# Will this change to a Trainium2 kernel pass its check?

The kernel runs 3 model parts in a row (vith, minicpm2, bitnet) on the 8 cores of one Trainium2 chip. It is written with Tile and Bass and kept as a source tree under src/, which a build step joins into one file. The check builds it, runs it in the instruction-level simulator with the race detector on, and compares the outputs with a reference. The source before the change passes.

## The change

~~~diff
--- a/src/bitnet/attention.py
+++ b/src/bitnet/attention.py
@@ -31,7 +31,7 @@
     for at, heads, b in pairs():
         nc.tensor.matmul(cols[:, heads, b], lhsT=kT[:, at, :], rhs=q[:, heads, b], start=True, stop=True)
     new = k.scratch((P, c.HEADS, SEQ), F32, "row32", 3)
-    nc.gpsimd.tensor_mul(by_group(new[:]), by_group(q), grouped(k.buf("b_turned")[:, c.HEADS :, :]))
+    nc.vector.tensor_mul(by_group(new[:]), by_group(q), grouped(k.buf("b_turned")[:, c.HEADS :, :]))
     flat = k.scratch((PAST, c.HEADS, SEQ), F32, "row32", 3)
     nc.vector.tensor_copy(flat[:], cols)
     rows = k.bank("sc", (HALF, 2, PAST + 1))
--- a/src/bitnet/ffn.py
+++ b/src/bitnet/ffn.py
@@ -28,14 +28,14 @@
     for n, f, r in factor:
         nc.vector.tensor_mul(hid[:n, f, :], a[:n, f, :], rise[:n, f, :])
 def send(k):
-    moves, every = [], box(k, "B1", CORES, c.FF_TILES, c.T)
+    moves, every = [], box(k, "A0", CORES, c.FF_TILES, c.T)
     for n, f in parts():
         flat = lambda t: t.rearrange("p f t -> p (f t)")
         out = every[:n, :, f, :].rearrange("p r f t -> p r (f t)")
         moves.append(gather(out, flat(k.buf("b_hid")[:n, f, :]), "R p f -> S p R f"))
     k.wire.send(*moves)
 def down(k):
-    hid, w, acc = box(k, "B1", CORES, c.FF_TILES, c.T), k.buf("b_wd"), k.bank("mm", (c.T, Q_OWN))
+    hid, w, acc = box(k, "A0", CORES, c.FF_TILES, c.T), k.buf("b_wd"), k.bank("mm", (c.T, Q_OWN))
     pairs = [(hid[:n, r, f, :], w[:n, r, f, :]) for f, (_, n) in enumerate(tiles()) for r in range(CORES)]
     accumulate(k.nc, acc, pairs)
     k.nc.vector.tensor_add(k.buf("b_y2")[:], acc, k.buf("b_x1")[:])
--- a/src/bitnet/plan.py
+++ b/src/bitnet/plan.py
@@ -22,8 +22,8 @@
     a.buf("b_wqkv", (P, c.TILES, Q_OWN + 2 * KV_OWN), BF16, "m_qkvA", "b_qkv")
     a.buf("b_wo", (P, c.TILES, Q_OWN), BF16, "m_ffnA2", "b_out")
     a.buf("b_wg", (P, c.TILES, FF_OWN), BF16, "m_ffnA2", "b_ffn")
-    a.buf("b_wu", (P, c.TILES, FF_OWN), BF16, "m_ffnB2", "b_ffn", over="m_wgu")
-    a.buf("b_wd", (c.FF_P, CORES, c.FF_TILES, Q_OWN), BF16, "m_ffnB", "end")
+    a.buf("b_wu", (P, c.TILES, FF_OWN), BF16, "m_ffnB2", "b_ffn", over="v_hidden")
+    a.buf("b_wd", (c.FF_P, CORES, c.FF_TILES, Q_OWN), BF16, "m_ffnB2", "end")
     a.buf("b_rope", (P, P), BF16, "start", "b_attn")
     a.buf("b_gm", (c.T, Q_OWN), BF16, "start", "b_out")
     a.buf("b_rms", (P, c.T), F32, "b_out", "b_ffn")
--- a/src/common/arena.py
+++ b/src/common/arena.py
@@ -42,7 +42,7 @@
         b = self.buffers[name] = Buffer(name, tuple(shape), dtype, self.at[first], self.at[last], over)
         if over:
             base = self.buffers[over]
-            assert base.last < b.first and b.bytes <= base.bytes, name
+            assert max(base.last, base.held) < b.first and b.bytes <= base.bytes, name
             base.held = b.last
     def solve(self):
         rng, best = random.Random(1), None
--- a/src/common/matmul.py
+++ b/src/common/matmul.py
@@ -3,8 +3,8 @@
     for i, (lhsT, rhs) in enumerate(pairs):
         inst = nc.tensor.matmul(out, lhsT=lhsT, rhs=rhs, start=i == 0, stop=i == last)
     return inst
-def keep_warm(k, n, ring="sc"):
-    out = k.bank(ring, (128, 512))
+def keep_warm(k, n):
+    out = k.bank("sc", (128, 512))
     for _ in range(n):
         k.nc.tensor.matmul(out, lhsT=k.buf("ident")[:], rhs=k.buf("warm")[:], start=True, stop=True)
 def fold(nc, out, ident, parts):
--- a/src/common/softmax.py
+++ b/src/common/softmax.py
@@ -1,6 +1,5 @@
 from dataclasses import dataclass
 from src.common.dims import ACT, ALU, AX, BF16, F32, P
-from src.common.matmul import keep_warm
 @dataclass
 class Item:
     t: int
@@ -38,7 +37,6 @@
             exponentials(k, it, rows[it.t].total(it.h))
         if it := at(i - 1):
             turn(k, it)
-        keep_warm(k, 1, "mm")
         if it := at(i - 2):
             rows[it.t].mix(it, values)
             if it.h == heads - 1:
--- a/src/minicpm2/plan.py
+++ b/src/minicpm2/plan.py
@@ -22,8 +22,8 @@
     a.buf("m_wqkv", (P, c.TILES, Q + 2 * K), BF16, "v_attn", "m_qkvB")
     for half in range(2):
         a.buf(f"m_wo{half}", (P, c.TILES // 2, c.D), BF16, "v_attn", "m_ffnA")
-    a.buf("m_wgu", (P, 2, c.TILES, c.FF_TILES * c.FF_P), BF16, "v_ffnA", "m_ffnB")
-    a.buf("m_wdown", (c.FF_P, c.FF_TILES, c.D), BF16, "v_ffnB", "m_ffnB2")
+    a.buf("m_wgu", (P, 2, c.TILES, c.FF_TILES * c.FF_P), BF16, "m_qkvA", "m_ffnB", over="v_hidden")
+    a.buf("m_wdown", (c.FF_P, c.FF_TILES, c.D), BF16, "v_ffnA", "m_ffnB2")
     a.buf("m_qA", (P, c.T), BF16, "m_qkvA", "m_qkvB")
     a.buf("m_qB", (c.HD, c.T), BF16, "m_qkvA", "m_qkvB")
     a.buf("m_kk", (P, c.T), BF16, "m_qkvA", "m_qkvB")
--- a/src/schedule.py
+++ b/src/schedule.py
@@ -7,7 +7,7 @@
 from src.bitnet import qkv as b_qkv
 from src.bitnet import rope as b_rope
 from src.common import consts, vectors
-from src.common.exchange import Wire, box
+from src.common.exchange import Wire
 from src.common.groups import A, B
 from src.common.matmul import keep_warm
 from src.common.order import gpsimd_behind
@@ -55,6 +55,7 @@
     b_rope.load(k)
     b_out_proj.load_gain(k)
     stream.issue(v_plan.LOADS)
+    v_plan.load_hidden(k, stream)
     consts.make(k)
     v_norm_in.load_own_rows(k, pid)
     stats = [v_norm_in.statistics(k, t) for t in A.range]
@@ -83,24 +84,23 @@
     warm = lambda times, n: (call(keep_warm, k, n) for _ in range(times))
     v_ffn.fold_bias(k)
     run(v_out_proj.project(k, A))
-    run(weave(v_out_proj.normalize(k, A), *spread(chain(*warm(3, 4)), 1, times=3)))
+    run(weave(v_out_proj.normalize(k, A), *spread(chain(*warm(3, 2)), 1, times=3)))
     run(v_out_proj.project(k, B))
-    run(weave(v_out_proj.normalize(k, B), *spread(chain(*warm(3, 4)), 1, times=3)))
+    run(weave(v_out_proj.normalize(k, B), *spread(chain(*warm(3, 2)), 1, times=3)))
     keep_warm(k, 6)
 def vith_to_minicpm2(k, stream):
     keys = b_cache.turn_keys(k)
-    m_plan.load_hidden(k, stream)
+    stream.issue(m_plan.DOWN_LOADS)
     run(weave(v_ffn.run(k, A), *spread(keys, 3, times=7)))
-    stream.issue(m_plan.DOWN_LOADS)
     first = chain(call(v_handover.finish, k, A), m_norm_in.run(k, A))
     run(weave(v_ffn.run(k, B), *spread(keys, 1, times=8), (6, first, 0)))
-    keep_warm(k, 8)
     stream.trickle(6)
+    m_plan.load_hidden(k, stream)
     stream.issue(b_plan.LOADS[:3])
+    keep_warm(k, 4)
     run(m_qkv.heads(k, A), call(v_handover.finish, k, B), m_norm_in.run(k, B))
     run(weave(m_attention.run(k, A), (3, v_handover.rows(k, A), 0)))
 def minicpm2_to_bitnet(k, stream):
-    keep_warm(k, 6)
     b_cache.load_values(k, stream)
     run(m_qkv.heads(k, B))
     run(m_out_proj.project(k, A))
@@ -108,11 +108,10 @@
     second, loads = m_out_proj.normalize(k, B), call(stream.issue, b_plan.LOADS[3:5])
     store = chain(call(gpsimd_behind, k, k.buf("m_x1B")[:, 0, :]), call(v_handover.store, k))
     run(weave(m_ffn.run(k, A), (3, chain(m_out_proj.project(k, B), loads, store), 0), *spread(second, 4)))
-    b_plan.load_down(k, stream)
     first = chain(call(m_handover.finish, k, A), b_norm_in.run(k))
-    ffn = [(6, first, 0), (8, m_handover.turn_rows(k, A), 0), (9, call(stream.issue, b_plan.LOADS[5:]), 0)]
-    ffn += [(9, call(b_norm_in.send_rows, k), 0)]
-    run(weave(m_ffn.run(k, B), *ffn))
+    loads = chain(call(stream.issue, b_plan.LOADS[5:]), call(b_plan.load_down, k, stream))
+    ffn = [(6, first, 0), (8, m_handover.turn_rows(k, A), 0), (9, loads, 0)]
+    run(weave(m_ffn.run(k, B), *ffn, (9, call(b_norm_in.send_rows, k), 0)))
 def bitnet(k):
     b_norm_in.in_order(k)
     b_qkv.run(k)
@@ -121,20 +120,19 @@
     m_handover.store(k, A)
     b_attention.run(k)
     b_attention.send(k)
-    keep_warm(k, 8)
-    m_handover.finish(k, B)
-    run(m_handover.turn_rows(k, B))
+    keep_warm(k, 4)
     b_out_proj.project(k)
     b_out_proj.send(k)
-    keep_warm(k, 16)
+    m_handover.finish(k, B)
+    keep_warm(k, 3)
     b_out_proj.turn(k)
     b_out_proj.inverse_rms(k)
-    m_handover.send_rows(k, B)
     b_ffn.up(k)
     b_ffn.send(k)
-    keep_warm(k, 22)
-    gpsimd_behind(k, box(k, "B1", 1))
+    run(m_handover.turn_rows(k, B))
+    m_handover.send_rows(k, B)
+    keep_warm(k, 8)
+    b_ffn.down(k)
     m_handover.store(k, B)
-    b_ffn.down(k)
     b_ffn.output(k, k.outs[2])
 
--- a/src/vith/ffn.py
+++ b/src/vith/ffn.py
@@ -3,9 +3,10 @@
 from src.common.exchange import box, scatter_tiles
 from src.common.groups import by_owner
 from src.common.matmul import accumulate
+from src.vith import plan
 from src.vith.config import C as c
 def fold_bias(k):
-    nc, w, n = k.nc, k.buf("v_wup"), c.FF_TILES
+    nc, w, n = k.nc, plan.w_up(k), c.FF_TILES
     b = k.scratch((P, c.TILES), BF16, "v_bm", 1)
     nc.vector.tensor_copy(b[:], vectors.cols(k, "vith_b_m"))
     acc = k.bank("st", (P, n))
@@ -14,15 +15,16 @@
     nc.vector.tensor_add(k.buf("v_bup")[:], acc, vectors.cols(k, "vith_b_up"))
 def up(k, g):
     nc, h, hid = k.nc, box(k, f"{g.name}0", CORES, c.TILES, g.mine), k.buf(f"v_hid{g.name}")
+    w_up = plan.w_up(k)
     for f in range(c.FF_TILES):
         acc = k.bank("mm", (P, g.tokens))
         cols = slice(f * P, (f + 1) * P)
-        accumulate(nc, acc, [(k.buf("v_wup")[:, i, cols], by_owner(h, i)) for i in range(c.TILES)])
+        accumulate(nc, acc, [(w_up[:, i, cols], by_owner(h, i)) for i in range(c.TILES)])
         nc.scalar.activation(hid[:, f, :], acc, ACT.Gelu_apprx_tanh, bias=k.buf("v_bup")[:, f : f + 1])
         yield
 def run(k, g):
     part = k.buf("v_part")
     yield from up(k, g)
-    yield from down.partial(k, c, k.buf(f"v_hid{g.name}"), k.buf("v_wdown"), part)
+    yield from down.partial(k, c, k.buf(f"v_hid{g.name}"), plan.w_down(k), part)
     scatter_tiles(k, box(k, f"{g.name}1", CORES, c.TILES, g.mine), part[:])
 
--- a/src/vith/plan.py
+++ b/src/vith/plan.py
@@ -22,8 +22,6 @@
 ]
 LOADS = [
     Load("v_wo", "vith_w_o", "(p k) n -> p k n"),
-    Load("v_wup", "vith_w_up"),
-    Load("v_wdown", "vith_w_down"),
 ]
 def plan(a):
     a.buf("v_x", (P, CHUNKS, c.D), BF16, "start", "v_qkv")
@@ -37,8 +35,7 @@
     for w in ("v_wq", "v_wk", "v_wv"):
         a.buf(w, (P, c.TILES, c.COLS), BF16, "start", "v_qkv")
     a.buf("v_wo", (P, c.TILES, c.D), BF16, "start", "v_out")
-    a.buf("v_wup", (P, c.TILES, c.FF_TILES * P), BF16, "start", "v_ffnB")
-    a.buf("v_wdown", (P, c.FF_TILES, c.D), BF16, "start", "v_ffnB")
+    a.buf("v_hidden", (P, 2, c.FF_TILES * c.D), BF16, "start", "v_ffnB")
     a.buf("v_qT", (c.HD, c.HEADS, c.T), BF16, "v_qkv", "v_attn")
     a.buf("v_kT", (c.HD, c.HEADS, c.T), BF16, "v_qkv", "v_attn")
     a.buf("v_v", (P, CHUNKS, c.COLS), BF16, "v_qkv", "v_attn")
@@ -53,4 +50,11 @@
         a.buf(f"v_h2{g.name}", (P, c.TILES, n), BF16, "v_out", ffn)
         a.buf(f"v_hid{g.name}", (P, c.FF_TILES, g.tokens), BF16, ffn, ffn)
         a.buf(f"v_rows{g.name}", (n, c.D), BF16, after, "m_qkvB")
+def w_up(k):
+    return k.buf("v_hidden")[:, 0, :].rearrange("p (k n) -> p k n", k=c.TILES)
+def w_down(k):
+    return k.buf("v_hidden")[:, 1, :].rearrange("p (k n) -> p k n", k=c.FF_TILES)
+def load_hidden(k, stream):
+    pairs = ((w_up(k), "vith_w_up"), (w_down(k), "vith_w_down"))
+    stream.fill(k.buf("v_hidden"), [(w, k.ins[n].rearrange("(k p) n -> p k n", p=P)) for w, n in pairs])
 
~~~

## Review

The diff moves the hidden exchange of src/bitnet/ffn.py from box B1 to box A0 and reorders the tail of src/schedule.py. What do send, down and output in src/bitnet/ffn.py do around that hunk?

~~~text
$ cat -n src/bitnet/ffn.py | sed -n '1,50p'
1	from src.bitnet import out_proj
2	from src.bitnet.config import C as c
3	from src.bitnet.config import FF_LAST, FF_OWN, Q_OWN
4	from src.common import root
5	from src.common.dims import ALU, CORES, F32
6	from src.common.exchange import box, gather
7	from src.common.matmul import accumulate
8	def tiles():
9	    return [(f * c.FF_P, min(c.FF_P, FF_OWN - f * c.FF_P)) for f in range(c.FF_TILES)]
10	def parts():
11	    return [(c.FF_P, slice(0, c.FF_TILES - 1)), (FF_LAST, slice(c.FF_TILES - 1, c.FF_TILES))]
12	def product(k, w):
13	    nc, h, acc = k.nc, k.buf("b_h2T"), k.bank("mm", (c.FF_P, c.FF_TILES, c.T))
14	    for f, (at, n) in enumerate(tiles()):
15	        accumulate(nc, acc[:n, f, :], [(k.buf(w)[:, m, at : at + n], h[:, m, :]) for m in range(c.TILES)])
16	    return acc
17	def up(k):
18	    nc, hid = k.nc, k.buf("b_hid")
19	    a, b = (k.scratch((c.FF_P, c.FF_TILES, c.T), F32, "row32", 3) for _ in range(2))
20	    gate = product(k, "b_wg")
21	    out_proj.spread_rms(k)
22	    factor = [(n, f, k.buf("b_rms")[:n, :].unsqueeze(1).broadcast_to([n, f.stop - f.start, c.T])) for n, f in parts()]
23	    for n, f, r in factor:
24	        nc.vector.scalar_tensor_tensor(a[:n, f, :], gate[:n, f, :], 0.0, r, ALU.max, ALU.mult)
25	        nc.scalar.square(a[:n, f, :], a[:n, f, :])
26	        nc.vector.tensor_mul(a[:n, f, :], a[:n, f, :], r)
27	    rise = product(k, "b_wu")
28	    for n, f, r in factor:
29	        nc.vector.tensor_mul(hid[:n, f, :], a[:n, f, :], rise[:n, f, :])
30	def send(k):
31	    moves, every = [], box(k, "B1", CORES, c.FF_TILES, c.T)
32	    for n, f in parts():
33	        flat = lambda t: t.rearrange("p f t -> p (f t)")
34	        out = every[:n, :, f, :].rearrange("p r f t -> p r (f t)")
35	        moves.append(gather(out, flat(k.buf("b_hid")[:n, f, :]), "R p f -> S p R f"))
36	    k.wire.send(*moves)
37	def down(k):
38	    hid, w, acc = box(k, "B1", CORES, c.FF_TILES, c.T), k.buf("b_wd"), k.bank("mm", (c.T, Q_OWN))
39	    pairs = [(hid[:n, r, f, :], w[:n, r, f, :]) for f, (_, n) in enumerate(tiles()) for r in range(CORES)]
40	    accumulate(k.nc, acc, pairs)
41	    k.nc.vector.tensor_add(k.buf("b_y2")[:], acc, k.buf("b_x1")[:])
42	def output(k, out):
43	    every = box(k, "B0", CORES, Q_OWN)[: c.T]
44	    k.nc.scalar.copy(every[:, 0, :], k.buf("b_y2")[:])
45	    root.send(k, [(lambda rank: every[:, rank, :], k.buf("b_y2")[:])], own=False)
46	    k.nc.sync.dma_start(out=out[:, :], in_=every.rearrange("p r n -> p (r n)"))
~~~

The lines showed send at 30-36 gathers b_hid into the box and down at 37-41 reads it by matmul; output at 43 uses box B0. How does src/common/exchange.py, imported at line 6, place a box, wait on earlier readers of it, and count semaphores?

~~~text
$ cat -n src/common/exchange.py | sed -n '1,80p'
1	from dataclasses import dataclass
2	from src.common.dims import BF16, F32, P, WORLD
3	BOXES = {
4	    "A0": (P, 3072),
5	    "A1": (P, 3840),
6	    "B0": (P, 3072),
7	    "B1": (P, 3072),
8	    "X": (P, 320),
9	}
10	SUMS = "sums"
11	def plan(arena, first, last):
12	    for name, (p, cols) in BOXES.items():
13	        arena.buf(f"box_{name}", (p, cols), BF16, first, last)
14	    arena.buf(f"box_{SUMS}", (P, 8), F32, first, last)
15	@dataclass
16	class Move:
17	    out: object
18	    src: object
19	    how: dict
20	def gather(out, src, pattern):
21	    return Move(out, src, dict(repeat=pattern))
22	def scatter(out, src, pattern):
23	    return Move(out, src, dict(rearrange=pattern))
24	class Wire:
25	    def __init__(self, k, stack, sends, dram):
26	        self.dram = {name: k.nc.dram_tensor(name, list(shape), BF16) for name, shape in dram.items()}
27	        boxes = [k.buf(f"box_{name}")[:] for name in (*BOXES, SUMS)]
28	        whole = [t[tuple(slice(None) for _ in t.shape)] for t in self.dram.values()]
29	        self.cc = stack.enter_context(k.tc.collective(replica_groups=WORLD, shared_outs=[*boxes, *whole], sems=sends))
30	        self.sems = list(self.cc.sems)
31	    def take(self):
32	        return self.sems.pop(0)
33	    def send(self, *moves):
34	        sem, total = self.take(), 0
35	        for m in moves:
36	            total += self.cc.remote_dma_broadcast_einops(m.out, m.src, remote_sem=sem, **m.how)
37	        self.cc.wait_inc(sem, total, acquire=[m.out for m in moves])
38	def box(k, name, *dims):
39	    n, letters = 1, "abcd"[: len(dims)]
40	    for d in dims:
41	        n *= d
42	    v = k.buf(f"box_{name}")[:, :n]
43	    if len(dims) == 1:
44	        return v
45	    sizes = dict(zip(letters[:-1], dims))
46	    return v.rearrange(f"p ({' '.join(letters)}) -> p {' '.join(letters)}", **sizes)
47	def gather_tiles(k, out, src):
48	    flat = src.rearrange("p m t -> p (m t)")
49	    k.wire.send(gather(out.rearrange("p r m t -> p r (m t)"), flat, "R p f -> S p R f"))
50	def scatter_tiles(k, out, src):
51	    flat = lambda t: t.rearrange("p r m t -> p r (m t)")
52	    k.wire.send(scatter(flat(out), flat(src), "R p S f -> S p R f"))
53	def scatter_mix(k, out, src):
54	    k.wire.send(scatter(out, src, "R (S j) t n -> S (t j) R n"))
~~~

Exchange lines 33-37 show one fresh semaphore per send and an acquire of the receiver's box, with no credit from receivers; so a remote write to A0 depends on every peer being past older reads. Which calls in the whole of src/ use each box or send on the wire?

~~~text
$ grep -rnE 'box\(|wire\.send|gather_tiles\(|scatter_tiles\(|scatter_mix\(|root\.send|wire\.take|wire\.dram|remote_|wait_inc|gpsimd_behind' src
src/minicpm2/handover.py:7:    acc = down.folded(k, box(k, f"{g.name}1", CORES, c.TILES, g.mine))
src/minicpm2/norm_in.py:8:    gather_tiles(k, box(k, f"{g.name}0", CORES, c.TILES, g.mine), h)
src/minicpm2/attention.py:20:            out = box(k, f"{g.name}1", CORES, c.COLS)[: g.mine]
src/minicpm2/attention.py:21:            scatter_mix(k, out, mix[:])
src/minicpm2/ffn.py:8:    nc, h, hid = k.nc, box(k, f"{g.name}0", CORES, c.TILES, g.mine), k.buf(f"m_hid{g.name}")
src/minicpm2/ffn.py:25:    scatter_tiles(k, box(k, f"{g.name}1", CORES, c.TILES, g.mine), part[:])
src/minicpm2/out_proj.py:6:    mix = box(k, f"{g.name}1", c.D)[: g.mine]
src/minicpm2/out_proj.py:11:    gather_tiles(k, box(k, f"{g.name}0", CORES, c.TILES, g.mine), h2)
src/minicpm2/qkv.py:9:    nc, w, hg, kk = k.nc, k.buf("m_wqkv"), box(k, f"{g.name}0", CORES, c.TILES, g.mine), k.buf("m_kk")
src/minicpm2/qkv.py:22:    nc, w, hg = k.nc, k.buf("m_wqkv"), box(k, f"{g.name}0", CORES, c.TILES, g.mine)
src/schedule.py:13:from src.common.order import gpsimd_behind
src/schedule.py:109:    store = chain(call(gpsimd_behind, k, k.buf("m_x1B")[:, 0, :]), call(v_handover.store, k))
src/schedule.py:136:    gpsimd_behind(k, box(k, "B1", 1))
src/common/output.py:4:    every = k.wire.dram[name]
src/common/output.py:7:    root.send(k, [(place(t), rows[i * OWN : (i + 1) * OWN, :]) for i, t in enumerate(g.range)])
src/common/output.py:9:    root.store(k, out[g.cols, :], k.wire.dram[name][g.cols, :])
src/common/order.py:1:def gpsimd_behind(k, value):
src/common/root.py:10:    sem, cc = k.wire.take(), k.wire.cc
src/common/root.py:14:                cc.remote_dma(
src/common/root.py:15:                    out_of(rank), src, remote_sem=sem,
src/common/root.py:20:            cc.wait_inc(sem, total, acquire=[out_of(r) for r in range(1, CORES) for out_of, _ in moves])
src/common/exchange.py:36:            total += self.cc.remote_dma_broadcast_einops(m.out, m.src, remote_sem=sem, **m.how)
src/common/exchange.py:37:        self.cc.wait_inc(sem, total, acquire=[m.out for m in moves])
src/common/exchange.py:38:def box(k, name, *dims):
src/common/exchange.py:47:def gather_tiles(k, out, src):
src/common/exchange.py:49:    k.wire.send(gather(out.rearrange("p r m t -> p r (m t)"), flat, "R p f -> S p R f"))
src/common/exchange.py:50:def scatter_tiles(k, out, src):
src/common/exchange.py:52:    k.wire.send(scatter(flat(out), flat(src), "R p S f -> S p R f"))
src/common/exchange.py:53:def scatter_mix(k, out, src):
src/common/exchange.py:54:    k.wire.send(scatter(out, src, "R (S j) t n -> S (t j) R n"))
src/vith/handover.py:9:    acc = down.folded(k, box(k, f"{g.name}1", CORES, c.TILES, g.mine))
src/vith/attention.py:22:    out = box(k, f"{g.name}1", CORES, c.COLS)[: g.mine]
src/vith/attention.py:23:    scatter_mix(k, out, k.buf(f"v_mix{g.name}")[:])
src/vith/ffn.py:16:    nc, h, hid = k.nc, box(k, f"{g.name}0", CORES, c.TILES, g.mine), k.buf(f"v_hid{g.name}")
src/vith/ffn.py:27:    scatter_tiles(k, box(k, f"{g.name}1", CORES, c.TILES, g.mine), part[:])
src/vith/out_proj.py:6:    mix = box(k, f"{g.name}1", c.D)[: g.mine]
src/vith/out_proj.py:11:    gather_tiles(k, box(k, f"{g.name}0", CORES, c.TILES, g.mine), k.buf(f"v_h2{g.name}")[:])
src/bitnet/norm_in.py:13:    gather_tiles(k, box(k, "A0", CORES, c.TILES, OWN), h)
src/bitnet/norm_in.py:17:    k.wire.send(scatter(box(k, "X", Q_OWN), rows, "R j (S n) -> S (R j) n"))
src/bitnet/norm_in.py:19:    src = box(k, "A0", CORES, c.TILES, OWN)[:, :SENDERS, :, :].rearrange("p r m j -> p m r j")
(53 lines in all)
~~~

The list stops at 40 of 53 lines; it showed bitnet norm_in.py:13 and 19 on A0, and m_ handover finish on the name1 box. The rest lies under src/bitnet: who else writes or reads A0 there?

~~~text
$ grep -rnE 'box\(|wire\.send|gather_tiles\(|scatter|root\.|k\.wire|def |row32|k\.bank\(|gpsimd|b_turned' src/bitnet
src/bitnet/norm_in.py:6:from src.common.exchange import box, gather_tiles, scatter
src/bitnet/norm_in.py:7:def run(k):
src/bitnet/norm_in.py:13:    gather_tiles(k, box(k, "A0", CORES, c.TILES, OWN), h)
src/bitnet/norm_in.py:14:def send_rows(k):
src/bitnet/norm_in.py:16:    k.nc.gpsimd.tensor_copy(rows[:, d:], rows[:, : c.D - d])
src/bitnet/norm_in.py:17:    k.wire.send(scatter(box(k, "X", Q_OWN), rows, "R j (S n) -> S (R j) n"))
src/bitnet/norm_in.py:18:def in_order(k):
src/bitnet/norm_in.py:19:    src = box(k, "A0", CORES, c.TILES, OWN)[:, :SENDERS, :, :].rearrange("p r m j -> p m r j")
src/bitnet/rope.py:5:def load(k):
src/bitnet/rope.py:11:def make(k):
src/bitnet/rope.py:13:    ps = k.bank("tr", (P, 2), BF16)
src/bitnet/plan.py:18:def plan(a):
src/bitnet/plan.py:37:    a.buf("b_turned", (P, c.HEADS + KV, SEQ), BF16, "b_attn", "b_attn")
src/bitnet/plan.py:46:def load_down(k, stream):
src/bitnet/attention.py:8:def turn_heads(k):
src/bitnet/attention.py:9:    nc, cols, turned = k.nc, k.buf("b_cols"), k.buf("b_turned")
src/bitnet/attention.py:11:    ps = k.bank("tr", (P, n, SEQ), BF16)
src/bitnet/attention.py:18:    qk = k.bank("mm", (P, c.HEADS + KV, SEQ))
src/bitnet/attention.py:22:def grouped(v):
src/bitnet/attention.py:24:def by_group(v):
src/bitnet/attention.py:26:def pairs():
src/bitnet/attention.py:28:def scores(k):
src/bitnet/attention.py:29:    nc, q, kT = k.nc, k.buf("b_turned")[:, : c.HEADS, :], k.buf("b_kT")
src/bitnet/attention.py:30:    cols = k.bank("sc", (PAST, c.HEADS, SEQ))
src/bitnet/attention.py:33:    new = k.scratch((P, c.HEADS, SEQ), F32, "row32", 3)
src/bitnet/attention.py:34:    nc.gpsimd.tensor_mul(by_group(new[:]), by_group(q), grouped(k.buf("b_turned")[:, c.HEADS :, :]))
src/bitnet/attention.py:35:    flat = k.scratch((PAST, c.HEADS, SEQ), F32, "row32", 3)
src/bitnet/attention.py:37:    rows = k.bank("sc", (HALF, 2, PAST + 1))
src/bitnet/attention.py:45:def softmax(k, rows):
src/bitnet/attention.py:55:def spread(k, name, column, dtype):
src/bitnet/attention.py:58:    out = k.bank("mm", (P, 2, HALF))
src/bitnet/attention.py:64:def mix(k, p, inv):
src/bitnet/attention.py:66:    turned = k.bank("tr", (PAST, 2, HALF), BF16)
src/bitnet/attention.py:71:    acc = k.bank("ac", (c.HD, c.HEADS, SEQ))
src/bitnet/attention.py:76:    new = k.scratch((P, c.HEADS, SEQ), F32, "row32", 3)
src/bitnet/attention.py:81:def run(k):
src/bitnet/attention.py:84:def send(k):
src/bitnet/attention.py:86:    k.wire.send(gather(box(k, "A0", CORES, COLS), flat, "R p f -> S p R f"))
src/bitnet/ffn.py:8:def tiles():
src/bitnet/ffn.py:10:def parts():
(79 lines in all)
~~~

Bitnet attention.py:86 gathers heads into A0, so ffn.send now overwrites a box that out_proj likely reads. Hazards: A0 overwritten while a peer reads, B1 kept for the later finish(B), arena overlap, reload order. Which boxes do project and send of bitnet out_proj, named in schedule.py's hunk, use?

~~~text
$ cat -n src/bitnet/out_proj.py | sed -n '1,60p'
1	from src.bitnet.config import C as c
2	from src.bitnet.config import Q_OWN, SEQ
3	from src.common import norms
4	from src.common.dims import ACT, ALU, AX, BF16, CORES, F32, P
5	from src.common.exchange import SUMS, box, gather
6	from src.common.matmul import accumulate
7	def load_gain(k):
8	    k.nc.sync.dma_start(out=k.buf("b_gm")[:], in_=k.ins["bitnet_g_m"].partition_broadcast(c.T))
9	def project(k):
10	    nc, mixT, x1 = k.nc, k.buf("b_mixT"), k.buf("b_x1")
11	    src = box(k, "A0", CORES, c.HEADS, SEQ).rearrange("p r h b -> p h r b")
12	    out = mixT[:].rearrange("p h (r b) -> p h r b", b=SEQ)
13	    half = c.HEADS // 2
14	    nc.vector.tensor_copy(out[:, :half], src[:, :half])
15	    nc.scalar.copy(out[:, half:], src[:, half:])
16	    acc = k.bank("mm", (c.T, Q_OWN))
17	    accumulate(nc, acc, [(mixT[:, h, :], k.buf("b_wo")[:, h, :]) for h in range(c.HEADS)])
18	    nc.vector.tensor_add(x1[:], acc, box(k, "X", Q_OWN)[: c.T])
19	    nc.vector.tensor_mul(k.buf("b_x1h")[:], x1[:], k.buf("b_gm")[:])
20	    sq = k.scratch((c.T, Q_OWN), F32, "row32", 3)
21	    nc.scalar.activation(sq[:], x1[:], ACT.Square, accum_out=k.buf("b_ssq")[:])
22	def send(k):
23	    rows = gather(box(k, "B0", CORES, Q_OWN)[: c.T], k.buf("b_x1h")[:], "R p n -> S p R n")
24	    sums = k.buf(f"box_{SUMS}")[: c.T, :].unsqueeze(2)
25	    k.wire.send(rows, gather(sums, k.buf("b_ssq")[:], "R p n -> S p R n"))
26	def turn(k):
27	    nc, rows, cols, step = k.nc, box(k, "B0", c.D)[: c.T, :], k.buf("b_h2T"), c.TILES // 4
28	    for n, a in enumerate(range(0, c.TILES, step)):
29	        ps = k.bank("sc", (P, step, c.T), BF16)
30	        for i in range(step):
31	            nc.tensor.transpose(ps[:, i, :], rows[:, a + i :: c.TILES], k.buf("ident")[: c.T, : c.T])
32	        k.copy(cols[:, a : a + step, :], ps)
33	def inverse_rms(k):
34	    nc = k.nc
35	    total = k.scratch((c.T, 1), F32, "b_r", 1)
36	    nc.vector.tensor_reduce(total[:], k.buf(f"box_{SUMS}")[: c.T, :], AX.X, ALU.add)
37	    r = norms.inverse_root(k, total[:], c.D, c.EPS)
38	    nc.vector.tensor_scalar_mul(k.buf("b_rms_diag")[:], k.buf("ident32")[: c.T, : c.T], r)
39	def spread_rms(k):
40	    out = k.bank("st", (P, c.T))
41	    k.nc.tensor.matmul(out, lhsT=k.buf("ones32")[: c.T, :], rhs=k.buf("b_rms_diag")[:], start=True, stop=True)
42	    k.nc.scalar.copy(k.buf("b_rms")[:], out)
~~~

Bitnet out_proj.py:11-19 copies A0 into b_mixT, and b_x1h, which send at 23 gathers, depends on both copies; b_hid depends on turn's B0 read, so A0 is ordered. schedule.py moves m_handover.send_rows and store: how do root.send and root.store, at src/common/root.py, wait and queue?

~~~text
$ cat -n src/common/root.py | sed -n '1,45p'
1	from concourse import mybir
2	from concourse.replica_groups import get_cc_xor_peer_info
3	from src.common.dims import CORES
4	NODE = 128
5	def arms(k):
6	    for arm in k.tc.SwitchCoreId([mybir.EngineType.Pool], n=NODE):
7	        rank = arm.logical % CORES
8	        yield rank, get_cc_xor_peer_info(arm.logical, rank)
9	def send(k, moves, own=True):
10	    sem, cc = k.wire.take(), k.wire.cc
11	    for rank, peer in arms(k):
12	        if rank:
13	            for out_of, src in moves:
14	                cc.remote_dma(
15	                    out_of(rank), src, remote_sem=sem,
16	                    pid=peer.peer_pid, routing_id=peer.peer_routing_id, dma_engine_mask=peer.peer_dma_mask,
17	                )
18	        else:
19	            total = sum(bin(get_cc_xor_peer_info(r, r).peer_dma_mask).count("1") for r in range(1, CORES)) * len(moves)
20	            cc.wait_inc(sem, total, acquire=[out_of(r) for r in range(1, CORES) for out_of, _ in moves])
21	            for out_of, src in moves if own else ():
22	                k.nc.gpsimd.dma_start(out=out_of(0), in_=src)
23	def store(k, out, buffer):
24	    for rank, _ in arms(k):
25	        if rank == 0:
26	            k.nc.gpsimd.dma_start(out=out, in_=buffer)
~~~

Root.py:6 and 11-22 put the remote sends and the root's wait_inc call in the arms of a switch on Pool; the moved send_rows follows ffn.send on every core, so hid moves precede it. Now the memory hazard: does src/common/arena.py place m_wgu and b_wu over v_hidden at its address and hold the region?

~~~text
$ cat -n src/common/arena.py | sed -n '1,80p'
1	import random
2	from dataclasses import dataclass
3	from src.common.dims import P, size
4	LIMIT = 188 * 1024
5	GRAIN = 64
6	ORDERS = 600
7	@dataclass
8	class Buffer:
9	    name: str
10	    shape: tuple
11	    dtype: object
12	    first: int
13	    last: int
14	    over: str = ""
15	    offset: int = -1
16	    held: int = -1
17	    @property
18	    def bytes(self):
19	        n = size(self.dtype)
20	        for d in self.shape[1:]:
21	            n *= d
22	        return -(-n // GRAIN) * GRAIN
23	    def meets(self, other):
24	        return self.first <= max(other.last, other.held) and other.first <= max(self.last, self.held)
25	def fit(order):
26	    done, offsets = [], {}
27	    for b in order:
28	        at = 0
29	        for o in sorted((o for o in done if o.meets(b)), key=lambda o: offsets[o.name]):
30	            if offsets[o.name] - at >= b.bytes:
31	                break
32	            at = max(at, offsets[o.name] + o.bytes)
33	        offsets[b.name] = at
34	        done.append(b)
35	    return offsets
36	class Arena:
37	    def __init__(self, stages):
38	        self.at = {s: i for i, s in enumerate(stages)}
39	        self.buffers, self.tiles, self.pool = {}, {}, None
40	    def buf(self, name, shape, dtype, first, last, over=""):
41	        assert name not in self.buffers and shape[0] <= P, name
42	        b = self.buffers[name] = Buffer(name, tuple(shape), dtype, self.at[first], self.at[last], over)
43	        if over:
44	            base = self.buffers[over]
45	            assert base.last < b.first and b.bytes <= base.bytes, name
46	            base.held = b.last
47	    def solve(self):
48	        rng, best = random.Random(1), None
49	        for n in range(ORDERS):
50	            noise = {b.name: 1 + (0.6 * rng.random() if n else 0) for b in self.buffers.values()}
51	            order = sorted((b for b in self.buffers.values() if not b.over), key=lambda b: (-b.bytes * noise[b.name], b.first, b.name))
52	            offsets = fit(order)
53	            peak = max(offsets[b.name] + b.bytes for b in order)
54	            if best is None or peak < best[0]:
55	                best = (peak, offsets)
56	            if peak <= LIMIT:
57	                break
58	        self.peak = best[0]
59	        assert self.peak <= LIMIT, f"SBUF plan needs {self.peak} bytes"
60	        for b in self.buffers.values():
61	            b.offset = best[1][b.over or b.name]
62	    def open(self, pool):
63	        self.pool = pool
64	    def tile(self, name):
65	        if name not in self.tiles:
66	            b = self.buffers[name]
67	            self.tiles[name] = self.pool.tile(list(b.shape), b.dtype, name=name, tag=name, offset=b.offset)
68	        return self.tiles[name]
~~~

Arena.py:42-46 and 60-61 put each over-buffer at its base's offset and hold the base; solve admits the plan up to 188 KiB. Which sizes apply to v_hidden and m_wgu, and where are stream.fill, issue and trickle defined?

~~~text
$ grep -rnE 'def (fill|issue|trickle|load_hidden|load_down|keep_warm|finish|turn_rows|send_rows|store)|class |^ +(FF|FF_P|FF_TILES|D|TILES|T|HEADS|HD|COLS)\b.*=|^(FF_OWN|FF_LAST|Q_OWN|OWN|STAGES)|C = |m_ffnB2|load_(hidden|down)|LOADS|stream\.(fill|issue|trickle)' src
src/minicpm2/handover.py:6:def finish(k, g):
src/minicpm2/handover.py:9:def turn_rows(k, g):
src/minicpm2/handover.py:11:def send_rows(k, g):
src/minicpm2/handover.py:13:def store(k, g):
src/minicpm2/config.py:2:C = Layer("minicpm2", T=512, D=1536, HEADS=3, HD=64, FF_P=120, FF_TILES=4, EPS=1e-6, SCALE=0.125, Y_SCALE=0.194)
src/minicpm2/plan.py:10:LOADS = [
src/minicpm2/plan.py:15:DOWN_LOADS = [Load("m_wdown", "minicpm2_w_down", p=c.FF_P)]
src/minicpm2/plan.py:26:    a.buf("m_wdown", (c.FF_P, c.FF_TILES, c.D), BF16, "v_ffnB", "m_ffnB2")
src/minicpm2/plan.py:46:    stream.fill(tile, [(tile[:], src)])
src/minicpm2/plan.py:47:def load_hidden(k, stream):
src/minicpm2/plan.py:50:    stream.fill(tile, copies)
src/schedule.py:35:    "m_qkvA", "m_qkvB", "m_ffnA", "m_ffnA2", "m_ffnB", "m_ffnB2", "b_qkv", "b_attn", "b_out", "b_ffn", "end",
src/schedule.py:51:    stream.issue(v_plan.QKV_LOADS)
src/schedule.py:57:    stream.issue(v_plan.LOADS)
src/schedule.py:78:    stream.issue(m_plan.LOADS)
src/schedule.py:79:    stream.trickle(3)
src/schedule.py:92:    m_plan.load_hidden(k, stream)
src/schedule.py:94:    stream.issue(m_plan.DOWN_LOADS)
src/schedule.py:98:    stream.trickle(6)
src/schedule.py:99:    stream.issue(b_plan.LOADS[:3])
src/schedule.py:108:    second, loads = m_out_proj.normalize(k, B), call(stream.issue, b_plan.LOADS[3:5])
src/schedule.py:111:    b_plan.load_down(k, stream)
src/schedule.py:113:    ffn = [(6, first, 0), (8, m_handover.turn_rows(k, A), 0), (9, call(stream.issue, b_plan.LOADS[5:]), 0)]
src/common/output.py:3:def send_rows(k, rows, g, name):
src/common/output.py:8:def store_rows(k, out, g, name):
src/common/layer.py:3:class Layer:
src/common/arena.py:8:class Buffer:
src/common/arena.py:36:class Arena:
src/common/groups.py:4:class Group:
src/common/dims.py:11:OWN = 16
src/common/banks.py:11:class Banks:
src/common/stream.py:7:class Load:
src/common/stream.py:13:class Stream:
src/common/stream.py:18:    def trickle(self, depth):
src/common/stream.py:20:    def fill(self, tile, copies):
src/common/stream.py:32:    def issue(self, loads):
src/common/root.py:23:def store(k, out, buffer):
src/common/matmul.py:6:def keep_warm(k, n, ring="sc"):
src/common/exchange.py:16:class Move:
src/common/exchange.py:24:class Wire:
(62 lines in all)
~~~

The grep put Stream in src/common/stream.py at lines 13-32 and printed minicpm2's D 1536, FF_TILES 4, FF_P 120, so m_wgu takes 2*12*480*2 = 23040 bytes; vith's sizes did not show. Which queue and wait do fill, issue and trickle use, now that m_wgu reloads v_hidden's bytes?

~~~text
$ cat -n src/common/stream.py | sed -n '1,60p'
1	from dataclasses import dataclass
2	from src.common.dims import P, size
3	RING = 8
4	FULL = (RING, 512 * 1024)
5	TRICKLE = 128 * 1024
6	@dataclass
7	class Load:
8	    buf: str
9	    src: str
10	    layout: str = "(k p) n -> p k n"
11	    p: int = P
12	    cols: tuple = ()
13	class Stream:
14	    def __init__(self, k):
15	        self.k, self.n, self.at = k, 0, 0
16	        self.depth, self.piece = FULL
17	        self.sems = [k.tc.alloc_semaphore(f"stream{i}") for i in range(RING)]
18	    def trickle(self, depth):
19	        self.depth, self.piece, self.at = depth, TRICKLE, 0
20	    def fill(self, tile, copies):
21	        sync, self.n = self.k.nc.sync, self.n + 1
22	        pieces = [p for dst, src in copies for p in split(dst, src, self.piece)]
23	        sems = [self.sems[(self.at + i) % self.depth] for i in range(min(self.depth, len(pieces)))]
24	        self.at += len(pieces)
25	        done = {(s, 16 * len(range(j, len(pieces), self.depth))): [tile[:]] for j, s in enumerate(sems)}
26	        with self.k.tc.tile_critical(name=f"load{self.n}", done=done):
27	            for i, (dst, src) in enumerate(pieces):
28	                sem, turn = sems[i % self.depth], i // self.depth
29	                if turn:
30	                    sync.wait_ge(sem, 16 * turn)
31	                sync.dma_start(out=dst, in_=src).then_inc(sem, 16)
32	    def issue(self, loads):
33	        for buf in dict.fromkeys(load.buf for load in loads):
34	            tile, copies = self.k.buf(buf), []
35	            for load in (x for x in loads if x.buf == buf):
36	                src = self.k.ins[load.src].rearrange(load.layout, p=load.p)
37	                a, b = load.cols or (0, src.shape[2])
38	                copies.append((tile[: load.p, :, a:b], src))
39	            self.fill(tile, copies)
40	def split(dst, src, most):
41	    total = size(dst.dtype)
42	    for d in dst.shape:
43	        total *= d
44	    k, n = dst.shape[1], -(-total // most)
45	    step = max(1, k // n)
46	    return [(dst[:, i : min(i + step, k)], src[:, i : min(i + step, k)]) for i in range(0, k, step)]
47	def burst(k, name, tile, copies, engine):
48	    sem = k.tc.alloc_semaphore(name)
49	    with k.tc.tile_critical(name=name, done={(sem, 16 * len(copies)): [tile[:]]}):
50	        for dst, src in copies:
51	            engine.dma_start(out=dst, in_=src).then_inc(sem, 16)
~~~

Stream.py:25-31 tie each load to its tile through tile_critical; m_wgu's load comes after all of v_ffn.run(B). What is open is b_wd, now from m_ffnB2 and loaded at step 9 of m_ffn.run(B): which m_ buffers of src/minicpm2/plan.py end at m_ffnB though that run still uses them?

~~~text
$ cat -n src/minicpm2/plan.py | sed -n '8,52p'
8	SHARDS["minicpm2_w_down"] = (ALL, None)
9	VECTORS = [("minicpm2_g_a", c.TILES, P), ("minicpm2_g_m", c.TILES, P)]
10	LOADS = [
11	    Load("m_wqkv", "minicpm2_w_q", cols=(0, Q)),
12	    Load("m_wqkv", "minicpm2_w_k", cols=(Q, Q + K)),
13	    Load("m_wqkv", "minicpm2_w_v", cols=(Q + K, Q + 2 * K)),
14	]
15	DOWN_LOADS = [Load("m_wdown", "minicpm2_w_down", p=c.FF_P)]
16	PHASES = {"A": ("v_ffnB", "m_qkvA", "m_qkvB", "m_ffnA", "m_ffnB"), "B": ("m_qkvA", "m_qkvB", "m_ffnA", "m_ffnB", "b_qkv")}
17	def plan(a):
18	    a.buf("m_cs_rows", (P, 2, CHUNKS, TURNED), BF16, "start", "v_attn")
19	    a.buf("m_cs", (P, 2, 2, c.T), BF16, "start", "m_qkvB")
20	    a.buf("m_perm", (P, P), BF16, "start", "m_qkvB")
21	    a.buf("m_sign", (P, 3), F32, "start", "v_attn")
22	    a.buf("m_wqkv", (P, c.TILES, Q + 2 * K), BF16, "v_attn", "m_qkvB")
23	    for half in range(2):
24	        a.buf(f"m_wo{half}", (P, c.TILES // 2, c.D), BF16, "v_attn", "m_ffnA")
25	    a.buf("m_wgu", (P, 2, c.TILES, c.FF_TILES * c.FF_P), BF16, "v_ffnA", "m_ffnB")
26	    a.buf("m_wdown", (c.FF_P, c.FF_TILES, c.D), BF16, "v_ffnB", "m_ffnB2")
27	    a.buf("m_qA", (P, c.T), BF16, "m_qkvA", "m_qkvB")
28	    a.buf("m_qB", (c.HD, c.T), BF16, "m_qkvA", "m_qkvB")
29	    a.buf("m_kk", (P, c.T), BF16, "m_qkvA", "m_qkvB")
30	    a.buf("m_v", (P, CHUNKS, c.HD), BF16, "m_qkvA", "m_qkvB")
31	    a.buf("m_part", (P, CORES, c.TILES, GROUPS[0].mine), BF16, "m_ffnA", "b_qkv")
32	    for g in GROUPS:
33	        n, (arrive, attn, out, ffn, leave) = g.mine, PHASES[g.name]
34	        a.buf(f"m_x{g.name}", (P, c.TILES, n), BF16, arrive, out)
35	        a.buf(f"m_h{g.name}", (P, c.TILES, n), BF16, arrive, attn)
36	        a.buf(f"m_mix{g.name}", (P, g.chunks, c.COLS), BF16, attn, out)
37	        a.buf(f"m_mixT{g.name}", (P, c.TILES, n), BF16, out, out)
38	        a.buf(f"m_x1{g.name}", (P, c.TILES, n), F32, out, leave)
39	        a.buf(f"m_h2{g.name}", (P, c.TILES, n), BF16, out, ffn)
40	        a.buf(f"m_hid{g.name}", (c.FF_P, c.FF_TILES, g.tokens), BF16, ffn, ffn)
41	        a.buf(f"m_y{g.name}", (P, c.TILES, n), BF16, leave, "b_attn")
42	        a.buf(f"m_rows{g.name}", (n, c.D + (1024 if g is GROUPS[0] else 0)), BF16, leave, "b_out")
43	def load_out(k, stream, half):
44	    tile, n = k.buf(f"m_wo{half}"), c.TILES // 2
45	    src = k.ins["minicpm2_w_o"].rearrange("(p k) n -> p k n", p=P)[:, half * n : (half + 1) * n, :]
46	    stream.fill(tile, [(tile[:], src)])
47	def load_hidden(k, stream):
48	    tile = k.buf("m_wgu")
49	    copies = [(tile[:, i], k.ins[n].rearrange("(k p) n -> p k n", p=P)) for i, n in enumerate(("minicpm2_w_gate", "minicpm2_w_up"))]
50	    stream.fill(tile, copies)
~~~

Lines 16 and 33-42 answer it: m_hidB ends at m_ffnB, and m_x1B, m_yB and m_rowsB are declared to b_qkv, b_attn and b_out, though the diff's turn_rows(B) now follows b_ffn.send. Which buffers of src/bitnet/plan.py start after those stages and could be given their bytes?

~~~text
$ cat -n src/bitnet/plan.py | sed -n '1,56p'
1	from src.bitnet.config import C as c
2	from src.bitnet.config import FF_LAST, FF_OWN, KV, KV_OWN, PAIRS, PAST, Q_OWN, SEQ
3	from src.common.dims import BF16, CORES, F32, OWN, P
4	from src.common.stream import Load
5	ALL = ("core_a", "core_b", "hbm")
6	SHARDS = {f"bitnet_{n}": (None, ALL) for n in ("w_q", "w_k", "w_v", "w_o", "w_gate", "w_up", "w_down")}
7	SHARDS |= {f"bitnet_{n}": (ALL, None, None, None) for n in ("k_past", "v_past")}
8	SHARDS["bitnet_g_m"] = (ALL,)
9	VECTORS = [("bitnet_g_a", c.TILES, P)]
10	LOADS = [
11	    Load("b_wqkv", "bitnet_w_q", cols=(0, Q_OWN)),
12	    Load("b_wqkv", "bitnet_w_k", cols=(Q_OWN, Q_OWN + KV_OWN)),
13	    Load("b_wqkv", "bitnet_w_v", cols=(Q_OWN + KV_OWN, Q_OWN + 2 * KV_OWN)),
14	    Load("b_wo", "bitnet_w_o"),
15	    Load("b_wg", "bitnet_w_gate", "(p k) n -> p k n"),
16	    Load("b_wu", "bitnet_w_up", "(p k) n -> p k n"),
17	]
18	def plan(a):
19	    a.buf("b_kn", (P, PAIRS // 4, 4, c.HD), BF16, "v_attn", "v_ffnB")
20	    a.buf("b_kT", (P, PAIRS, PAST), BF16, "v_ffnA", "b_attn")
21	    a.buf("b_vn", (PAST, PAIRS, c.HD), BF16, "m_qkvB", "b_attn")
22	    a.buf("b_wqkv", (P, c.TILES, Q_OWN + 2 * KV_OWN), BF16, "m_qkvA", "b_qkv")
23	    a.buf("b_wo", (P, c.TILES, Q_OWN), BF16, "m_ffnA2", "b_out")
24	    a.buf("b_wg", (P, c.TILES, FF_OWN), BF16, "m_ffnA2", "b_ffn")
25	    a.buf("b_wu", (P, c.TILES, FF_OWN), BF16, "m_ffnB2", "b_ffn", over="m_wgu")
26	    a.buf("b_wd", (c.FF_P, CORES, c.FF_TILES, Q_OWN), BF16, "m_ffnB", "end")
27	    a.buf("b_rope", (P, P), BF16, "start", "b_attn")
28	    a.buf("b_gm", (c.T, Q_OWN), BF16, "start", "b_out")
29	    a.buf("b_rms", (P, c.T), F32, "b_out", "b_ffn")
30	    a.buf("b_rms_diag", (c.T, c.T), F32, "b_out", "b_ffn")
31	    a.buf("b_cs_row", (2, P), BF16, "start", "v_attn")
32	    a.buf("b_cs", (P, 2), F32, "start", "v_attn")
33	    a.buf("b_h", (P, c.TILES, OWN), BF16, "m_ffnB", "b_qkv")
34	    a.buf("b_hT", (P, c.TILES, c.T), BF16, "m_ffnB", "b_qkv")
35	    a.buf("b_qkv", (c.T, Q_OWN + 2 * KV_OWN), BF16, "m_ffnB", "b_attn")
36	    a.buf("b_cols", (P, c.HEADS + 2 * KV, SEQ), BF16, "b_attn", "b_attn")
37	    a.buf("b_turned", (P, c.HEADS + KV, SEQ), BF16, "b_attn", "b_attn")
38	    a.buf("b_mix", (P, c.HEADS, SEQ), BF16, "b_attn", "b_out")
39	    a.buf("b_mixT", (P, c.HEADS, c.T), BF16, "b_out", "b_out")
40	    a.buf("b_x1", (c.T, Q_OWN), F32, "b_out", "end")
41	    a.buf("b_x1h", (c.T, Q_OWN), BF16, "b_out", "b_ffn")
42	    a.buf("b_ssq", (c.T, 1), F32, "b_out", "b_ffn")
43	    a.buf("b_h2T", (P, c.TILES, c.T), BF16, "b_out", "b_ffn")
44	    a.buf("b_hid", (c.FF_P, c.FF_TILES, c.T), BF16, "b_ffn", "end")
45	    a.buf("b_y2", (c.T, Q_OWN), BF16, "end", "end")
46	def load_down(k, stream):
47	    tile, full = k.buf("b_wd"), c.FF_P * (c.FF_TILES - 1)
48	    rows = k.ins["bitnet_w_down"].rearrange("(r l) n -> r l n", r=CORES)
49	    copies = [(tile[:, :, f, :], rows[:, f * c.FF_P : (f + 1) * c.FF_P, :].rearrange("r p n -> p r n")) for f in range(c.FF_TILES - 1)]
50	    copies.append((tile[:FF_LAST, :, c.FF_TILES - 1, :], rows[:, full:, :].rearrange("r p n -> p r n")))
51	    stream.fill(tile, copies)
~~~

Lines 23-45 answer: b_cols, b_turned and b_mix start at b_attn, b_rms, b_rms_diag and b_mixT to b_h2T at b_out, b_hid at b_ffn, b_y2 at end, so their bytes could meet m_x1B or m_rowsB. Offsets stay open. The grep asks two things: vith's Layer sizes for arena.py:45, and who reads m_hidB and folds box B1 in partial and folded.

~~~text
$ grep -rnE 'Layer\(|^(FF_OWN|Q_OWN|KV_OWN|SEQ|GROUPS|A, B|A|B) ?=|def (partial|folded|weave)|folded|partial\(|\bhid\[|\bhid\b.*range|fold\(|m_x1|m_rows|m_y|m_hid' src
src/minicpm2/handover.py:7:    acc = down.folded(k, box(k, f"{g.name}1", CORES, c.TILES, g.mine))
src/minicpm2/handover.py:8:    add_scaled(k, k.buf(f"m_y{g.name}")[:], acc, c.Y_SCALE, k.buf(f"m_x1{g.name}")[:])
src/minicpm2/handover.py:10:    yield from transpose.to_rows(k, k.buf(f"m_rows{g.name}"), k.buf(f"m_y{g.name}"))
src/minicpm2/handover.py:12:    output.send_rows(k, k.buf(f"m_rows{g.name}")[:, : c.D], g, "y1")
src/minicpm2/config.py:2:C = Layer("minicpm2", T=512, D=1536, HEADS=3, HD=64, FF_P=120, FF_TILES=4, EPS=1e-6, SCALE=0.125, Y_SCALE=0.194)
src/minicpm2/plan.py:38:        a.buf(f"m_x1{g.name}", (P, c.TILES, n), F32, out, leave)
src/minicpm2/plan.py:40:        a.buf(f"m_hid{g.name}", (c.FF_P, c.FF_TILES, g.tokens), BF16, ffn, ffn)
src/minicpm2/plan.py:41:        a.buf(f"m_y{g.name}", (P, c.TILES, n), BF16, leave, "b_attn")
src/minicpm2/plan.py:42:        a.buf(f"m_rows{g.name}", (n, c.D + (1024 if g is GROUPS[0] else 0)), BF16, leave, "b_out")
src/minicpm2/ffn.py:8:    nc, h, hid = k.nc, box(k, f"{g.name}0", CORES, c.TILES, g.mine), k.buf(f"m_hid{g.name}")
src/minicpm2/ffn.py:20:        nc.vector.scalar_tensor_tensor(hid[:, f, :], t, 0.5, rise, ALU.mult, ALU.mult)
src/minicpm2/ffn.py:24:    yield from down.partial(k, c, k.buf(f"m_hid{g.name}"), k.buf("m_wdown"), part)
src/minicpm2/out_proj.py:7:    yield from residual.project(k, c, mix, [k.buf("m_wo0"), k.buf("m_wo1")], k.buf(f"m_mixT{g.name}"), k.buf(f"m_x{g.name}")[:], k.buf(f"m_x1{g.name}")[:])
src/minicpm2/out_proj.py:10:    yield from norms.rms_norm(k, h2, k.buf(f"m_x1{g.name}")[:], vectors.cols(k, "minicpm2_g_m"), c.EPS)
src/schedule.py:109:    store = chain(call(gpsimd_behind, k, k.buf("m_x1B")[:, 0, :]), call(v_handover.store, k))
src/common/down.py:4:def partial(k, cfg, hid, w, part):
src/common/down.py:10:            accumulate(k.nc, acc[:, m, :], [(w[: cfg.FF_P, f, cols], hid[: cfg.FF_P, f, :]) for f in range(cfg.FF_TILES)])
src/common/down.py:14:def folded(k, recv):
src/common/down.py:17:    fold(k.nc, acc.rearrange("p m t -> p (m t)"), k.buf("ident")[:], [recv[:, r, :, :].rearrange("p m t -> p (m t)") for r in range(CORES)])
src/common/groups.py:20:A, B = Group("A", 0, 2), Group("B", 2, 2)
src/common/groups.py:21:GROUPS = (A, B)
src/common/weave.py:16:def weave(main, *script):
src/common/matmul.py:10:def fold(nc, out, ident, parts):
src/vith/handover.py:9:    acc = down.folded(k, box(k, f"{g.name}1", CORES, c.TILES, g.mine))
src/vith/config.py:2:C = Layer("vith", T=512, D=1280, HEADS=2, HD=80, FF_P=128, FF_TILES=5, EPS=1e-6, SCALE=0.111803399)
src/vith/ffn.py:21:        nc.scalar.activation(hid[:, f, :], acc, ACT.Gelu_apprx_tanh, bias=k.buf("v_bup")[:, f : f + 1])
src/vith/ffn.py:26:    yield from down.partial(k, c, k.buf(f"v_hid{g.name}"), k.buf("v_wdown"), part)
src/bitnet/config.py:3:C = Layer("bitnet", T=96, D=2560, HEADS=20, HD=128, FF_P=128, FF_TILES=4, EPS=1e-6, SCALE=0.088388348)
src/bitnet/config.py:7:SEQ = C.T // CORES
src/bitnet/config.py:11:FF_OWN = 3456 // CORES
src/bitnet/norm_in.py:9:    y = k.buf("m_yA")[:, :, :OWN]
src/bitnet/norm_in.py:15:    rows, d = k.buf("m_rowsA")[:OWN, :], n * P
src/bitnet/ffn.py:29:        nc.vector.tensor_mul(hid[:n, f, :], a[:n, f, :], rise[:n, f, :])
src/bitnet/ffn.py:39:    pairs = [(hid[:n, r, f, :], w[:n, r, f, :]) for f, (_, n) in enumerate(tiles()) for r in range(CORES)]
~~~

The last lines give vith D 1280, FF_TILES 5, so v_hidden takes 2*5*1280*2 = 25600 bytes; they show finish(B) folding box B1 and m_hidB read by partial. Placement of m_x1B, m_yB, m_rowsB and m_hidB stays open. Does the changed kernel pass?

## Verdict

1. The change shares v_hidden between vith, m_wgu and b_wu, loads b_wd later, and moves finish(B) after b_out_proj.send and turn_rows(B), send_rows(B) after b_ffn.send.
2. The weightiest risk is the exchange: exchange.py:33-37 gives receivers no credit. handover.py:7 folds box B1. Before, finish(B) preceded out_proj.send, so ffn.send could reuse B1. Now ffn.send uses A0, so a peer's late fold of B1 meets no hidden data.
3. A0: out_proj.py:14-19 copies it into b_mixT, then b_x1 and b_x1h, which line 23 sends. turn at 27-32 reads those rows from every core before b_h2T and b_hid exist. Old A0 reads are ordered. The size is 8*4*96 = 3072, the limit at exchange.py:4.
4. Memory: v_hidden has 25600 bytes, m_wgu 2*12*480*2 = 23040, b_wu 20*432*2 = 17280; arena.py:42-46 holds the base. m_wgu loads after v_ffn.run(B).
5. Queues: root.py:10-22 makes the remote sends and the root's wait_inc call in the arms of a switch on Pool; send_rows(B) stands behind ffn.send on every core, so no cycle shows there.
6. Open: m_x1B, m_yB and m_rowsB are declared to b_qkv, b_attn and b_out but are used later, and m_hidB ends at m_ffnB while b_wd starts at m_ffnB2. The offsets and the total peak, PSUM slots and stream semaphore reuse were not worked out. A deadlock at the build is possible but likely does not occur.

Forecast: passes.

## The check

~~~text
tile_stack_vith_minicpm2_bitnet.py: 48 modules, 1565 lines
Relative error of output 0 in the simulator: 3.509e-03
Relative error of output 1 in the simulator: 3.940e-03
Relative error of output 2 in the simulator: 6.534e-03
1 passed
~~~

## What the pass rests on

The check passed, with output errors of 3.509e-03, 3.940e-03 and 6.534e-03, so none of the open overlaps made the check fail. The choice to test is the A0 box in src/bitnet/ffn.py lines 31 and 38: with B1 again, does the late fold at handover.py:7 meet a peer's hidden data?

The choice of A0 at src/bitnet/ffn.py lines 31 and 38 keeps the hidden gather off B1. finish(B), whose handover.py:7 folds B1, now follows b_out_proj.send, so a core's last send before the hidden gather no longer proves that its fold is done. With B1, a peer's remote write of b_hid has no order against another core's fold, because exchange.py:33-37 carries no credit. The race detector should report that write against the matmul read of B1.

~~~diff
--- a/src/bitnet/ffn.py
+++ b/src/bitnet/ffn.py
@@ -28,14 +28,14 @@
     for n, f, r in factor:
         nc.vector.tensor_mul(hid[:n, f, :], a[:n, f, :], rise[:n, f, :])
 def send(k):
-    moves, every = [], box(k, "A0", CORES, c.FF_TILES, c.T)
+    moves, every = [], box(k, "B1", CORES, c.FF_TILES, c.T)
     for n, f in parts():
         flat = lambda t: t.rearrange("p f t -> p (f t)")
         out = every[:n, :, f, :].rearrange("p r f t -> p r (f t)")
         moves.append(gather(out, flat(k.buf("b_hid")[:n, f, :]), "R p f -> S p R f"))
     k.wire.send(*moves)
 def down(k):
-    hid, w, acc = box(k, "A0", CORES, c.FF_TILES, c.T), k.buf("b_wd"), k.bank("mm", (c.T, Q_OWN))
+    hid, w, acc = box(k, "B1", CORES, c.FF_TILES, c.T), k.buf("b_wd"), k.bank("mm", (c.T, Q_OWN))
     pairs = [(hid[:n, r, f, :], w[:n, r, f, :]) for f, (_, n) in enumerate(tiles()) for r in range(CORES)]
     accumulate(k.nc, acc, pairs)
     k.nc.vector.tensor_add(k.buf("b_y2")[:], acc, k.buf("b_x1")[:])
~~~

Likely a data race: the build should succeed, and the race detector should stop the run with a RaceCondition on box_B1 between a remote write of the hidden gather and a peer's matmul read in folded.

~~~text
tile_stack_vith_minicpm2_bitnet.py: 48 modules, 1565 lines
E   concourse.bass_interp.WorkerRaceCondition: Worker process crashed during simulation: 1 (exit code 1), 2 (exit code 1), 4 (exit code 1), 5 (exit code 1), 6 (exit code 1), 7 (exit code 1)
E   Worker 1 raised bass_rust.RaceCondition: Multi-core race on box_B1_672: prior op issued by core 0, current op issued by core 1 (detected on core 0)
E   WRITE(box_B1_672) without proper synchronization with prior op READ(box_B1_672) which is core 0 PE instruction #3933, but this WRITE is only synchronized with core 0 PE instructions through #3929.
E   Prior Instruction I-4350 :  PE Matmult out=[dt.float32@mm_4348_set:[[512, 128], [1, 384]]] in=[dt.bfloat16@box_B1_672_set+384:[[3072, 128], [1, 384]], dt.bfloat16@ident_232_set:[[128, 128], [1, 128]]] start_tensor_calc=False stop_tensor_calc=False tile_size=(128, 128) tile_position=(0, 0) ldweights=False  layer=timed_kernel
E   Current Instruction I-4577 :  PL RemoteDMABroadcastHostgenTriggerAnt wait:S[DVE_88]>=241 out=[dt.bfloat16@box_B1_672_set:[[3072, 128], [384, 8], [1, 288]]] in=[dt.bfloat16@b_hid_4400_set:[[384, 128], [1, 288]]] contiguous_bytes=576 remote_sem=136 remote_sem_name=collective_22_88 local_sem_update=SyncUpdate(sync_type='semaphore', id=157, ant_name='DMAHOSTGEN1_88', update_mode='sem-add-imm', update_value=16, update_reg=None) src_stride_d=0 src_stride_i=262144 src_stride_j=0 dst_stride_s=768 dst_stride_i=262144 dst_stride_j=0 dim_i=128 dim_j=1 dst_shared=False cce=0 cce_dtype=0 replica_group_size=8 port_peer_only=False  layer=timed_kernel
E   Prior READ AP: PhysicalAccessPattern(ap=[[3072, 128], [1, 384]], offset=384, dtype=dt.bfloat16, dynamic_ap_info=None, memref='box_B1_672', memsetref='box_B1_672_set', shape_register=None, bass_ap=None)
E   Current WRITE AP: PhysicalAccessPattern(ap=[[3072, 128], [1, 288]], offset=384, dtype=dt.bfloat16, dynamic_ap_info=None, memref='box_B1_672', memsetref='box_B1_672_set', shape_register=None, bass_ap=None)
E   Shadow view of prior READ:1933
E   Shadow view of current WRITE:2776
E   Prior Instruction Traceback:
E     File "test_sim_stack_vith_minicpm2_bitnet.py", line 1161, in test_tile_stack_vith_minicpm2_bitnet
E       _rtest()
E     File "test_sim_stack_vith_minicpm2_bitnet.py", line 867, in test_tile_stack_vith_minicpm2_bitnet
E       _ret = tile_stack_vith_minicpm2_bitnet_kernel(tc, ins, outs)
E     File "src/main.py:30, in tile_stack_vith_minicpm2_bitnet_kernel
E       schedule__program(common_kernel__Kernel(tc, ins, outs, arena, banks, small), stack)
E     File "src/schedule.py:46, in schedule__program
E       schedule__bitnet(k)
E     File "src/schedule.py:126, in schedule__bitnet
E       minicpm2_handover__finish(k, common_groups__B)
E     File "src/minicpm2/handover.py:7, in minicpm2_handover__finish
E       acc = common_down__folded(k, common_exchange__box(k, f"{g.name}1", common_dims__CORES, minicpm2_config__C.TILES, g.mine))
E     File "src/common/down.py:17, in common_down__folded
E       common_matmul__fold(k.nc, acc.rearrange("p m t -> p (m t)"), k.buf("ident")[:], [recv[:, r, :, :].rearrange("p m t -> p (m t)") for r in range(common_dims__CORES)])
E     File "src/common/matmul.py:11, in common_matmul__fold
E       common_matmul__accumulate(nc, out, [(ident, p) for p in parts])
E     File "src/common/matmul.py:4, in common_matmul__accumulate
E       inst = nc.tensor.matmul(out, lhsT=lhsT, rhs=rhs, start=i == 0, stop=i == last)
E   Current Instruction Traceback:
E     File "test_sim_stack_vith_minicpm2_bitnet.py", line 1161, in test_tile_stack_vith_minicpm2_bitnet
E       _rtest()
E     File "test_sim_stack_vith_minicpm2_bitnet.py", line 867, in test_tile_stack_vith_minicpm2_bitnet
E       _ret = tile_stack_vith_minicpm2_bitnet_kernel(tc, ins, outs)
E     File "src/main.py:30, in tile_stack_vith_minicpm2_bitnet_kernel
E       schedule__program(common_kernel__Kernel(tc, ins, outs, arena, banks, small), stack)
E     File "src/schedule.py:46, in schedule__program
E       schedule__bitnet(k)
E     File "src/schedule.py:131, in schedule__bitnet
E       bitnet_ffn__send(k)
E     File "src/bitnet/ffn.py:36, in bitnet_ffn__send
...
E       trigger = self.tc.nc.gpsimd.remote_dma_broadcast_einops(
E     File "concourse/bass.py", line 830, in remote_dma_broadcast_einops
E   (The other workers' errors are in this exception's `raised`, and on stderr.)
1 failed
~~~

## Why

In the version that passed, b_ffn.send writes the hidden gather into box A0. Each core's A0 copies at out_proj.py:14-15 feed b_x1h, which b_out_proj.send gathers, and every core's b_hid depends on the gathered rows. finish(B), whose fold at handover.py:7 reads box B1, now stands after b_out_proj.send. With B1 put back, the run stopped with a RaceCondition: core 1's remote write met core 0's PE read #3933 but was synchronized only through #3929, which bears out A0. The runs do not isolate the shared v_hidden bytes, the later b_wd load, or the lifetimes of m_x1B, m_yB, m_rowsB and m_hidB.

In the source before the change and in the version that passed, earlier reads of the hidden gather's box preceded b_out_proj.send in program order; in the failed try a fold of it followed.

Read before the verdict: src/bitnet/ffn.py:1-50, src/common/exchange.py:1-80, src/bitnet/out_proj.py:1-60, src/common/root.py:1-45, src/common/arena.py:1-80, src/common/stream.py:1-60, src/minicpm2/plan.py:8-52, src/bitnet/plan.py:1-56.
